# Will this change to a Trainium2 kernel pass its check?

The kernel runs 4 model parts in a row (lintf, samvit, mingru, tinystar) on the 8 cores of one Trainium2 chip. It is written with Tile and Bass and kept as a source tree under src/, which a build step joins into one file. The check builds it, runs it in the instruction-level simulator with the race detector on, and compares the outputs with a reference. The source before the change passes.

## The change

~~~diff
--- a/src/common/consts.py
+++ b/src/common/consts.py
@@ -8,7 +8,6 @@
     ("const", "eps6", [P, 1], F32),
     ("const", "flag_state", [P, 1], F32),
     ("const", "flag_k", [P, 1], F32),
-    ("const", "flag_hidden", [P, 1], F32),
     ("const", "flag_sums", [P, 1], F32),
     ("const", "flag_normed", [P, 1], F32),
     ("const", "flag_z", [P, 1], F32),
--- a/src/mingru/own.py
+++ b/src/mingru/own.py
@@ -20,9 +20,10 @@
         chips[arm.logical // CORES] = chips.get(arm.logical // CORES, 0) + n
     assert len(set(chips.values())) == 1, chips
     return chips.popitem()[1]
+def prepare(k):
+    k.pool.tensor_copy(k.t["min_xs"][:].rearrange("p c k -> p k c"), k.t["sam_y"][:, 0:KT, :])
 def send(k):
     xs, recv = k.t["min_xs"], k.t["min_xr"]
-    k.pool.tensor_copy(xs[:].rearrange("p c k -> p k c"), k.t["sam_y"][:, 0:KT, :])
     for arm in k.tc.SwitchCoreId([POOL], n=128):
         rank = arm.logical % CORES
         for to in range(CORES):
--- a/src/schedule.py
+++ b/src/schedule.py
@@ -89,7 +89,7 @@
         s.holds(k.t["lin_rows0"])
 def samvit(k, take):
     exchange.pair_swap(k, "k", [(k.t["sam_k"][:, 1], k.t["sam_k"][:, 0])])
-    take(4, "flag_k")
+    take(7, "flag_k")
     with section(k, "sam_v") as s:
         project_in.values(k, s)
     exchange.pair_swap(k, "v", [(k.t["sam_v"][64:128, :], k.t["sam_v"][0:64, :])])
@@ -102,10 +102,8 @@
     first_half_mixed(k)
     loaded(k, "sam_wv", "sam_wq", "sam_wo")
     with section(k, "sam_attention") as s:
-        s.raises(k.t["flag_hidden"], s.dve)
         sam_second.attend(k, s, sam_attention.run(k, s))
     exchange.pair_swap(k, "hidden_in", [(k.t["sam_hp"][:], k.t["sam_ho"][:])])
-    take(2, "flag_hidden")
     tables.use(k, "gelu")
     with section(k, "sam_up_own") as s:
         sam_second.up(k, s, "o")
@@ -128,6 +126,7 @@
         between = []
         stats.normed(k, s, None, lambda: between.extend(lin_second.projected(k, s, 0)))
     exchange.all_gather(k, "normed", k.t["min_h"][:], k.t["min_sh"][:].rearrange(FLAT), "R p c -> S p R c")
+    own.prepare(k)
     take(2, "flag_normed", pause=1.5)
     with section(k, "lin_output0") as s:
         lin_second.output(k, s, 0, between[0], None)
@@ -141,9 +140,9 @@
     with section(k, "min_gates") as s:
         s.raises(k.t["flag_z"], s.dve)
         gates.run(k, s)
-    own.send(k)
     tables.use(k, "gelu")
     exchange.all_to_all(k, "z", k.t["min_z"][:], k.t["min_zs"][:].rearrange(FLAT), "R p (S c) -> S p R c")
+    own.send(k)
     take(6, "flag_z")
     own.receive(k)
     with section(k, "tin_pair_keys") as s:
@@ -151,7 +150,7 @@
     first_half_mlp(k)
     outputs.send(k, "y1")
     outputs.send(k, "y0", 0)
-    take(3)
+    take(2)
     outputs.store(k, "y1")
     outputs.store(k, "y0")
     loaded(k, "min_wo", *(f"min_{n}" for n in ("gate0", "gate1", "gate2", "down0", "down1")), "tin_wq", "tin_wkk", "tin_v", "tin_wo")
~~~

## Review

The change moves takes of flag_k from 4 to 7, drops the flag_hidden take, lowers the last take to 2, splits own.send into own.prepare and own.send, and moves own.send behind the z all_to_all. This read asks what src/schedule.py lines 1 to 80 say about take and its order.

~~~text
$ cat -n src/schedule.py | sed -n '1,80p'
1	from contextlib import ExitStack
2	from src import outputs, setup
3	from src.common import arena, consts, exchange, rows, tables, vectors
4	from src.common.kit import Kit
5	from src.common.ring import Ring
6	from src.common.section import loaded, section
7	from src.common.stream import Stream
8	from src.lintf import loads as lin_loads
9	from src.lintf import mix, norm_in, query, state
10	from src.lintf import plan as lin_plan
11	from src.lintf import second as lin_second
12	from src.mingru import gates, own, stats
13	from src.mingru import loads as min_loads
14	from src.mingru import plan as min_plan
15	from src.mingru import second as min_second
16	from src.samvit import attention as sam_attention
17	from src.samvit import bias as sam_bias
18	from src.samvit import loads as sam_loads
19	from src.samvit import plan as sam_plan
20	from src.samvit import project_in
21	from src.samvit import second as sam_second
22	from src.tinystar import attention as tin_attention
23	from src.tinystar import keys as tin_keys
24	from src.tinystar import loads as tin_loads
25	from src.tinystar import plan as tin_plan
26	from src.tinystar import queries
27	from src.tinystar import second as tin_second
28	SLOTS = 16
29	FLAT = "p a b -> p (a b)"
30	ORDER = [*range(16), 6, 7, 8, 9, 1, 11, 12, 13, 14, 2, 3]
31	PLANS = (consts.PLAN, vectors.PLAN, lin_plan.TENSORS, sam_plan.TENSORS, min_plan.TENSORS, tin_plan.TENSORS)
32	def run(tc, ins, outs):
33	    with ExitStack() as es:
34	        k = Kit(tc, ins, outs)
35	        es.enter_context(arena.placed(k, PLANS, SLOTS, min_plan.APART))
36	        k.gathers = outputs.gathers(k)
37	        es.enter_context(exchange.opened(k, k.gathers))
38	        es.enter_context(tc.manual_schedule())
39	        groups = [*lin_loads.loads(ins), *sam_loads.loads(ins), *min_loads.loads(ins), *tin_loads.loads(ins)]
40	        groups[15:15] = [tin_loads.past(ins, "k")]
41	        groups[24:24] = [tin_loads.past(ins, "v")]
42	        take = Stream(k, groups, ORDER).take
43	        setup.first(k, take)
44	        lintf(k, take)
45	        samvit(k, take)
46	        mingru(k, take)
47	        tinystar(k, take)
48	def lintf(k, take):
49	    with section(k, "lin_in") as s:
50	        s.raises(k.t["flag_state"], s.act, s.dve)
51	        state.run(k, s, norm_in.run(k, s, norm_in.stats(k, s)))
52	    exchange.all_gather(k, "state", k.t["lin_parts"][:], k.t["lin_part"][:].rearrange(FLAT), "R p c -> S p R c")
53	    take(6, "flag_state", pause=1)
54	    with section(k, "lin_q") as s:
55	        query.run(k, s)
56	    with section(k, "sam_bias_in") as s:
57	        sam_bias.prepare(k, s)
58	    vectors.load(k, "samvit", k.pool)
59	    vectors.load(k, "mingru", k.pool)
60	    setup.zeros(k)
61	    with section(k, "cols_lintf") as s:
62	        vectors.columns(k, s, "lintf", 2)
63	    k.filler = sam_bias.filler(k)
64	    loaded(k, "lin_wo", "lin_up0", "lin_up1", "lin_down0", "lin_down1", "sam_wk")
65	    with section(k, "lin_attend1") as s:
66	        x2 = lin_second.output(k, s, 1, *lin_second.projected(k, s, 1, mix.mixed(k, s, 1, mix.state(k, s))))
67	        ready = lin_second.normed(k, s, 1, *x2)
68	        tables.use(k, "gelu")
69	        ring = Ring(*lin_plan.REST[1]["ring"])
70	        sam_bias.collect(k, s, ring)
71	        m = lin_second.down(k, s, ring, 1, x2[0], lin_second.up(k, s, ring, ready))
72	        tables.use(k, "ln_exp")
73	        vectors.columns(k, s, "samvit", 3)
74	        s.raises(k.t["flag_k"], s.act)
75	        project_in.keys(k, s, project_in.normed(k, s, m))
76	def first_half_mixed(k):
77	    with section(k, "lin_mixed0") as s:
78	        mix.mixed(k, s, 0)
79	def first_half_norm(k):
80	    with section(k, "lin_norm0") as s:
~~~

Those lines gave a Stream built from groups and ORDER whose take is passed to each part, with taken counts per gate. This read asks what src/schedule.py, lines 76 to 155, runs around the changed takes and own.send.

~~~text
$ cat -n src/schedule.py | sed -n '76,155p'
76	def first_half_mixed(k):
77	    with section(k, "lin_mixed0") as s:
78	        mix.mixed(k, s, 0)
79	def first_half_norm(k):
80	    with section(k, "lin_norm0") as s:
81	        lin_second.normed(k, s, 0, None, None)
82	def first_half_mlp(k):
83	    with section(k, "lin_mlp0") as s:
84	        ring = Ring(*lin_plan.REST[0]["ring"])
85	        marks = lin_second.up(k, s, ring)
86	        tables.use(k, "ln_exp")
87	        m = lin_second.down(k, s, ring, 0, None, marks)
88	        rows.to_rows(k, s, k.t["lin_y0"], k.t["lin_rows0"][:], lin_plan.REST[0]["rows"], [m])
89	        s.holds(k.t["lin_rows0"])
90	def samvit(k, take):
91	    exchange.pair_swap(k, "k", [(k.t["sam_k"][:, 1], k.t["sam_k"][:, 0])])
92	    take(4, "flag_k")
93	    with section(k, "sam_v") as s:
94	        project_in.values(k, s)
95	    exchange.pair_swap(k, "v", [(k.t["sam_v"][64:128, :], k.t["sam_v"][0:64, :])])
96	    with section(k, "sam_q") as s:
97	        project_in.queries(k, s)
98	        rows.to_rows(k, s, k.t["lin_y1"], k.t["lin_rows1"][:], lin_plan.REST[1]["rows"])
99	        s.holds(k.t["lin_rows1"], k.t["lin_y1"])
100	    outputs.send(k, "y0", 1)
101	    vectors.load(k, "tinystar", k.pool)
102	    first_half_mixed(k)
103	    loaded(k, "sam_wv", "sam_wq", "sam_wo")
104	    with section(k, "sam_attention") as s:
105	        s.raises(k.t["flag_hidden"], s.dve)
106	        sam_second.attend(k, s, sam_attention.run(k, s))
107	    exchange.pair_swap(k, "hidden_in", [(k.t["sam_hp"][:], k.t["sam_ho"][:])])
108	    take(2, "flag_hidden")
109	    tables.use(k, "gelu")
110	    with section(k, "sam_up_own") as s:
111	        sam_second.up(k, s, "o")
112	    with section(k, "min_cols") as s:
113	        stats.half_bias(k, s, vectors.columns(k, s, "mingru", 0))
114	    loaded(k, "sam_up0", "sam_up1", "sam_down0", "sam_down1")
115	    with section(k, "sam_sums") as s:
116	        s.raises(k.t["flag_sums"], s.act)
117	        sam_second.sums(k, s)
118	    exchange.pair_swap(k, "sums", [(k.t["sam_recv"][:], k.t["sam_send"][:])])
119	    take(1, "flag_sums")
120	    with section(k, "sam_own") as s:
121	        sam_second.own(k, s)
122	    tables.use(k, "ln_exp")
123	def mingru(k, take):
124	    with section(k, "sam_finish") as s:
125	        sam_second.finish(k, s, 4)
126	    with section(k, "min_stats") as s:
127	        s.raises(k.t["flag_normed"], s.dve)
128	        between = []
129	        stats.normed(k, s, None, lambda: between.extend(lin_second.projected(k, s, 0)))
130	    exchange.all_gather(k, "normed", k.t["min_h"][:], k.t["min_sh"][:].rearrange(FLAT), "R p c -> S p R c")
131	    take(2, "flag_normed", pause=1.5)
132	    with section(k, "lin_output0") as s:
133	        lin_second.output(k, s, 0, between[0], None)
134	    first_half_norm(k)
135	    tables.use(k, "silu")
136	    with section(k, "tin_cols") as s:
137	        vectors.columns(k, s, "tinystar", 4)
138	    with section(k, "sam_rows") as s:
139	        rows.to_rows(k, s, k.t["sam_y"], k.t["sam_rows"][:], sam_plan.ROWS)
140	        s.holds(k.t["sam_y"], k.t["sam_rows"], k.t["ident"])
141	    with section(k, "min_gates") as s:
142	        s.raises(k.t["flag_z"], s.dve)
143	        gates.run(k, s)
144	    own.send(k)
145	    tables.use(k, "gelu")
146	    exchange.all_to_all(k, "z", k.t["min_z"][:], k.t["min_zs"][:].rearrange(FLAT), "R p (S c) -> S p R c")
147	    take(6, "flag_z")
148	    own.receive(k)
149	    with section(k, "tin_pair_keys") as s:
150	        tin_keys.pair_keys(k, s)
151	    first_half_mlp(k)
152	    outputs.send(k, "y1")
153	    outputs.send(k, "y0", 0)
154	    take(3)
155	    outputs.store(k, "y1")
~~~

The first lines of src/schedule.py left open how take turns a count and a flag into loads. This read asks how src/common/stream.py, as imported there, chooses groups, slots and the flag wait.

~~~text
$ cat -n src/common/stream.py | sed -n '1,70p'
1	from math import prod
2	from src.common.arena import SLOT
3	from src.common.kit import P
4	RUN = 1024
5	SEMS = 4
6	PATTERNS = {1: ("p (a) -> p a",), 2: ("p (a b) -> p a b",), 3: ("p (a b c) -> p a b c",)}
7	def whole(src, *shape):
8	    return [(lambda v: v, src)], shape
9	def strips(run, src, *shape):
10	    n = shape[-1]
11	    return [(lambda v, c=c: v[:, :, c : min(c + run, n)], src[:, :, c : min(c + run, n)]) for c in range(0, n, run)], shape
12	def cols(w, lo=0, hi=None, run=RUN):
13	    hi = w.shape[1] if hi is None else hi
14	    return strips(run, w[:, lo:hi].rearrange("(k p) n -> p k n", p=P), w.shape[0] // P, hi - lo)
15	def rows(w, lo, hi, run=RUN):
16	    return strips(run, w[lo * P : hi * P, :].rearrange("(k p) n -> p k n", p=P), hi - lo, w.shape[1])
17	def side_by_side(*ws):
18	    kk, n = ws[0].shape
19	    pieces = [(lambda v, i=i: v[:, :, i, :], w[:, :].rearrange("(k p) n -> p k n", p=P)) for i, w in enumerate(ws)]
20	    return pieces, (kk // P, len(ws), n)
21	class Stream:
22	    def __init__(self, k, groups, order):
23	        self.k, self.groups, self.order, self.next = k, list(groups), order, 0
24	        self.sems = [k.tc.alloc_semaphore(f"load{i}") for i in range(SEMS)]
25	        self.gates = k.tc.alloc_semaphore("gate")
26	    def load(self):
27	        k, i, group, sem = self.k, self.order[self.next], self.groups[self.next], self.sems[self.next % SEMS]
28	        slot, at, n, done = k.slots[i], 0, 0, {}
29	        with k.tc.tile_critical(name=f"load{self.next}", done=done):
30	            for name, (pieces, shape) in group:
31	                size = prod(shape)
32	                view = slot[:, at : at + size].rearrange(*PATTERNS[len(shape)], **dict(zip("abc", shape)))
33	                for select, src in pieces:
34	                    k.sp.dma_start(out=select(view), in_=src).then_inc(sem, 16)
35	                    n += 16
36	                k.w[name], k.slot_of[name] = view, slot
37	                at += size
38	            assert at <= SLOT, group
39	            done[(sem, n)] = [slot[:]]
40	        self.next += 1
41	    def gate(self, names, sent=False, pause=0):
42	        k, ts = self.k, [self.k.t[name][:] for name in names]
43	        with k.tc.tile_critical(name=f"gate{self.next}", done={(self.gates, 1): ts}):
44	            (k.sp.clobber_nop if sent else k.sp.keepalive_nop)([k.sp.lower_ap(t) for t in ts])
45	            if pause:
46	                k.sp.nop(cycle_cnt=int(pause * 1200))
47	            k.sp.nop().then_inc(self.gates, 1)
48	    def take(self, n, *names, sent=False, pause=0):
49	        if names:
50	            self.gate(names, sent, pause)
51	        for _ in range(n):
52	            self.load()
~~~

src/common/stream.py showed that take(n) issues the next n loads on k.sp, slot from ORDER, semaphore number next modulo SEMS, which is 4, after one gate if flag names are given. This read asks what setup.first takes before the first flagged take, so that load numbers can be counted.

~~~text
$ cat -n src/setup.py | sed -n '1,60p'
1	from concourse.bass import ds
2	from src.common import consts, mm, tables, vectors
3	from src.common.section import section
4	from src.samvit import bias as sam_bias
5	from src.tinystar import keys as tin_keys
6	def first(k, take):
7	    for name in vectors.ROWS:
8	        k.dve.memset(k.t[f"vec_{name}"][:], 0.0)
9	    vectors.load(k, "first", k.act)
10	    pid = k.sp.partition_id()
11	    for half in range(2):
12	        rows = k.ins["lintf_x"][ds(pid * 64 + half * 512, 64), :]
13	        k.sp.dma_start(out=k.t["lin_x"][half * 64 : half * 64 + 64, :], in_=rows)
14	    take(1)
15	    vectors.load(k, "lintf", k.sp)
16	    take(1)
17	    tables.use(k, "ln_exp")
18	    sam_bias.load(k, k.sp)
19	    take(1)
20	    with section(k, "consts") as s:
21	        consts.make(k, s)
22	    with section(k, "warm") as s:
23	        mm.idle(k, s, 14, 0)
24	        s.holds(k.banks[0])
25	    k.dve.memset(k.t["lin_v"][:, :, 128:129], 1.0)
26	    k.dve.memset(k.t["lin_sbd"][:], 0.0)
27	    k.pid = k.pool.partition_id()
28	    k.pool.memset(k.t["sam_q"][:], 0.0)
29	def zeros(k):
30	    with section(k, "masks") as s:
31	        tin_keys.masks(k, s)
~~~

The stream leaves the group numbers open. This read asks which groups src/lintf/loads.py returns, being the first list joined in src/schedule.py line 39.

~~~text
$ cat -n src/lintf/loads.py | sed -n '1,40p'
1	from src.common.stream import cols, rows
2	def loads(ins):
3	    yield [("lin_wk", cols(ins["lintf_w_k"])), ("lin_wv", cols(ins["lintf_w_v"]))]
4	    yield [("lin_wq", cols(ins["lintf_w_q"])), ("lin_wo", cols(ins["lintf_w_o"]))]
5	    for i in range(2):
6	        yield [(f"lin_up{i}", cols(ins["lintf_w_mup"], i * 1024, i * 1024 + 1024, run=(256, 1024)[i]))]
7	    for i in range(2):
8	        yield [(f"lin_down{i}", rows(ins["lintf_w_mdown"], i * 8, i * 8 + 8))]
~~~

This read asks which groups src/mingru/loads.py returns, being the third list joined in src/schedule.py line 39.

~~~text
$ cat -n src/mingru/loads.py | sed -n '1,40p'
1	from src.common.stream import cols, rows, side_by_side
2	def loads(ins):
3	    yield [("min_w3", side_by_side(*(ins["mingru_w_" + c] for c in "yuf")))]
4	    yield [("min_wo", rows(ins["mingru_w_o"], 0, 8))]
5	    for i in range(3):
6	        at = i * 512, i * 512 + 512
7	        yield [(f"min_gate{i}", cols(ins["mingru_w_mgate"], *at)), (f"min_up{i}", cols(ins["mingru_w_mup"], *at))]
8	    yield [("min_down0", rows(ins["mingru_w_mdown"], 0, 8, run=256))]
9	    yield [("min_down1", rows(ins["mingru_w_mdown"], 8, 12, run=256))]
~~~

The diff moves code of src/mingru/own.py. This read asks what send and receive do, which engines they use, and which semaphores and switches they hold.

~~~text
$ cat -n src/mingru/own.py | sed -n '1,60p'
1	from concourse.libnrt import ArmIdentity
2	from concourse.replica_groups import get_cc_xor_peer_info
3	from src.common.cores import CORES
4	from src.common.rank0 import POOL, transfer
5	from src.mingru.config import FIRST, KT, LAST, N, T
6	HAS = 64
7	def pieces(to):
8	    for at, n, column in ((to * FIRST, FIRST, 0), (T - 8 * LAST + to * LAST, LAST, FIRST)):
9	        end = at + n
10	        while at < end:
11	            m = min(end, at // HAS * HAS + HAS) - at
12	            yield at // HAS, at % HAS, column, m
13	            at, column = at + m, column + m
14	def increments(to):
15	    arms, chips = [ArmIdentity(i, n=128) for i in range(128)], {}
16	    for arm in arms:
17	        rank = arm.logical % CORES
18	        bits = get_cc_xor_peer_info(arm.logical, rank ^ to).peer_dma_mask.bit_count() if rank != to else 0
19	        n = sum(bits for has, *_ in pieces(to) if has == rank)
20	        chips[arm.logical // CORES] = chips.get(arm.logical // CORES, 0) + n
21	    assert len(set(chips.values())) == 1, chips
22	    return chips.popitem()[1]
23	def send(k):
24	    xs, recv = k.t["min_xs"], k.t["min_xr"]
25	    k.pool.tensor_copy(xs[:].rearrange("p c k -> p k c"), k.t["sam_y"][:, 0:KT, :])
26	    for arm in k.tc.SwitchCoreId([POOL], n=128):
27	        rank = arm.logical % CORES
28	        for to in range(CORES):
29	            for has, c, column, n in pieces(to):
30	                if has == rank != to:
31	                    peer = get_cc_xor_peer_info(arm.logical, rank ^ to)
32	                    transfer(k, "x", recv[:, column : column + n, :], xs[:, c : c + n, :], peer)
33	def receive(k):
34	    xs, recv, own = k.t["min_xs"], k.t["min_xr"], k.t["min_own"]
35	    for arm in k.tc.SwitchCoreId([POOL], n=128):
36	        rank = arm.logical % CORES
37	        k.cc.wait_inc(k.cc_sem["x"], increments(rank), acquire=[recv[:]])
38	        for has, c, column, n in pieces(rank):
39	            src = xs[:, c : c + n, :] if has == rank else recv[:, column : column + n, :]
40	            k.pool.tensor_copy(own[:, :, column : column + n], src.rearrange("p c k -> p k c"))
~~~

The moved send stands beside exchange.all_to_all of src/schedule.py line 146. This read asks how src/common/exchange.py orders its engines, semaphores and tiles.

~~~text
$ cat -n src/common/exchange.py | sed -n '1,80p'
1	from contextlib import contextmanager
2	from concourse import mybir
3	from concourse.replica_groups import get_hbm_peer
4	from src.common.cores import GROUPS
5	POOL = mybir.EngineType.Pool
6	BUFFERS = {
7	    "state": ("lin_parts",),
8	    "k": ("sam_k",),
9	    "v": ("sam_v",),
10	    "hidden_in": ("sam_hp",),
11	    "sums": ("sam_recv",),
12	    "normed": ("min_h",),
13	    "x": ("min_xr",),
14	    "z": ("min_z",),
15	    "step": ("tin_hh",),
16	    "step_sums": ("tin_parts",),
17	    "y3": ("tin_rows",),
18	}
19	@contextmanager
20	def opened(k, gathers):
21	    outs = [k.t[n][:] for names in BUFFERS.values() for n in names] + [g[:, :] for g in gathers.values()]
22	    names = [*BUFFERS, *gathers]
23	    with k.tc.collective(replica_groups=GROUPS, sems=len(names), shared_outs=outs) as cc:
24	        k.cc, k.cc_sem = cc, dict(zip(names, cc.sems))
25	        yield
26	def all_gather(k, name, dst, src, pattern):
27	    inc = k.cc.remote_dma_broadcast_einops(dst, src, remote_sem=k.cc_sem[name], repeat=pattern)
28	    k.cc.wait_inc(k.cc_sem[name], inc, acquire=[dst])
29	def all_to_all(k, name, dst, src, pattern):
30	    inc = k.cc.remote_dma_broadcast_einops(dst, src, remote_sem=k.cc_sem[name], rearrange=pattern)
31	    k.cc.wait_inc(k.cc_sem[name], inc, acquire=[dst])
32	def pair_swap(k, name, moves):
33	    sem = k.cc_sem[name]
34	    for arm in k.tc.SwitchCoreId([POOL], n=128):
35	        to = get_hbm_peer(arm.pa)
36	        for dst, src in moves:
37	            k.cc.remote_dma(dst, src, remote_sem=sem, pid=to.peer_pid, routing_id=to.peer_routing_id, dma_engine_mask=to.peer_dma_mask)
38	    k.cc.wait_inc(sem, 16 * len(moves), acquire=[dst for dst, _ in moves])
~~~

The takes moved relative to slot readers. This read asks how src/common/arena.py places the tiles and slots, and what SLOT and APART mean.

~~~text
$ cat -n src/common/arena.py | sed -n '1,80p'
1	from contextlib import contextmanager
2	from src.common.kit import BF, F32, P
3	PRIVATE = ("const", "recv", "keys")
4	SHARED = ("even", "odd")
5	SLOT = 4608
6	def size_of(shape, dtype):
7	    n = 4 if dtype == F32 else 2
8	    for s in shape[1:]:
9	        n *= s
10	    return (n + 31) // 32 * 32
11	def layout(plans, slots):
12	    end = {r: 0 for r in PRIVATE + SHARED}
13	    spots = {}
14	    for plan in plans:
15	        at = {r: end[r] if r in PRIVATE else 0 for r in end}
16	        for region, name, shape, dtype, *over in plan:
17	            assert name not in spots, name
18	            if over:
19	                spots[name] = spots[over[0]]
20	                continue
21	            spots[name] = (region, at[region])
22	            at[region] += size_of(shape, dtype)
23	        for r in end:
24	            end[r] = max(end[r], at[r])
25	    base, total = {}, slots * SLOT * 2
26	    for r in PRIVATE + SHARED:
27	        base[r], total = total, total + end[r]
28	    return {name: base[region] + at for name, (region, at) in spots.items()}, total
29	def check_apart(plans, spots, apart):
30	    size = {name: size_of(shape, dtype) for plan in plans for _, name, shape, dtype, *_ in plan}
31	    for ones, others in apart:
32	        for a in ones:
33	            for b in others:
34	                assert spots[a] + size[a] <= spots[b] or spots[b] + size[b] <= spots[a], (a, b)
35	@contextmanager
36	def placed(k, plans, slots, apart=()):
37	    nc = k.nc
38	    spots, total = layout(plans, slots)
39	    check_apart(plans, spots, apart)
40	    with nc.sbuf_tensor("arena", [P, total // 2], BF) as arena:
41	        base = nc.lookup_mloc(arena).addr
42	        for plan in plans:
43	            for _, name, shape, dtype, *_ in plan:
44	                k.t[name] = nc.alloc_sbuf_tensor_at(name, list(shape), dtype, offset=base + spots[name])
45	        k.slots = [nc.alloc_sbuf_tensor_at(f"slot{i}", [P, SLOT], BF, offset=base + i * SLOT * 2) for i in range(slots)]
46	        k.banks = [nc.alloc_psum_tensor(f"bank{i}", [P, 512], F32) for i in range(8)]
47	        yield
48	def bank(k, i, shape, dtype=F32, base=0):
49	    n = 1
50	    for s in shape[1:]:
51	        n *= s
52	    ap = k.banks[i][:, :]
53	    if dtype == BF:
54	        ap = ap.bitcast(BF)
55	    ap = ap[base : base + shape[0], 0:n]
56	    if len(shape) == 3:
57	        ap = ap.rearrange("p (a b) -> p a b", a=shape[1])
58	    return ap
~~~

The last reads gave load slots: ORDER sends load 24 to slot 14, while own.send's min_xs is now written before the gates. This grep asks for all lines of src/ that name min_xs, min_xr, flag_hidden, k.slots, APART, min_own or slot_of.

~~~text
$ grep -rnE 'min_xs|min_xr|flag_hidden|k\.slots|APART|min_own|slot_of' src
src/tinystar/queries.py:24:    s.holds(h, qs, q, k.t["swap"], k.t["ident"], k.t["vec_tinystar"], k.slot_of["tin_wq"], k.banks[plan.SWAP])
src/tinystar/queries.py:34:    s.holds(kn, vn, k.slot_of["tin_wkk"])
src/tinystar/attention.py:68:    s.holds(vn, rinv, mix, tmp, p, k.t["ones"], k.t["swap"], k.slot_of["tin_k"], *(k.banks[b] for b in (plan.MIX, plan.ACROSS)))
src/tinystar/keys.py:24:    s.holds(slot, k.slot_of[name])
src/tinystar/keys.py:27:    tail = pair_up(k, s, "tin_k", k.slot_of["lin_wk"])
src/tinystar/keys.py:33:        s.holds(k.t["tin_kt"], k.t["tin_tt"], k.t["ident"], k.slot_of["lin_wk"], *(k.banks[b] for b in banks))
src/tinystar/keys.py:47:    tail = pair_up(k, s, "tin_v", k.slot_of["tin_k"])
src/tinystar/second.py:14:    s.holds(y, mix, x2, x2b, hn, *(k.t["tin_" + n] for n in ("sq", "c", "t", "rstd")), k.slot_of["tin_wo"])
src/tinystar/second.py:25:    s.holds(k.t["tin_hh"], hid, part, k.t["ident"], k.t["vec_tinystar"], k.slot_of["tin_up0"])
src/samvit/project_in.py:15:    s.holds(h, k.t["ident"], k.t["vec_samvit"], k.slot_of["sam_wk"])
src/samvit/project_in.py:24:    s.holds(h, k.t["ident"], k.t["vec_samvit"], k.slot_of["sam_wv"])
src/samvit/project_in.py:30:    s.holds(h, q, k.t["ident"], k.t["vec_samvit"], k.slot_of["sam_wq"], k.banks[plan.Q])
src/samvit/second.py:14:    s.holds(y, mix, x2, x2b, h, *(k.t["sam_" + n] for n in ("sq", "c", "t", "rstd")), k.slot_of["sam_wo"])
src/samvit/second.py:20:    s.holds(h, hid, k.t["ident"], k.t["vec_samvit"], k.slot_of["sam_up0"], k.slot_of["sam_up1"])
src/samvit/second.py:25:    s.holds(k.t["sam_hid" + who], k.slot_of["sam_down0"], k.slot_of["sam_down1"])
src/schedule.py:35:        es.enter_context(arena.placed(k, PLANS, SLOTS, min_plan.APART))
src/schedule.py:105:        s.raises(k.t["flag_hidden"], s.dve)
src/schedule.py:108:    take(2, "flag_hidden")
src/common/section.py:42:    k.pool.keepalive_nop([k.pool.lower_ap(k.slot_of[name][:]) for name in names])
src/common/kit.py:13:        self.t, self.banks, self.w, self.slot_of, self.filler = {}, [], {}, {}, None
src/common/arena.py:45:        k.slots = [nc.alloc_sbuf_tensor_at(f"slot{i}", [P, SLOT], BF, offset=base + i * SLOT * 2) for i in range(slots)]
src/common/stream.py:28:        slot, at, n, done = k.slots[i], 0, 0, {}
src/common/stream.py:36:                k.w[name], k.slot_of[name] = view, slot
src/common/consts.py:11:    ("const", "flag_hidden", [P, 1], F32),
src/common/exchange.py:13:    "x": ("min_xr",),
src/mingru/gates.py:11:    s.holds(h, k.slot_of["min_w3"])
src/mingru/plan.py:4:    ("recv", "min_xr", [P, 40, 4], BF),
src/mingru/plan.py:5:    ("odd", "min_xs", [P, 64, 4], BF),
src/mingru/plan.py:11:    ("even", "min_own", [P, 4, 40], BF),
src/mingru/plan.py:31:APART = [(("lin_x2", "lin_hn", "lin_hid", "lin_y0"), ("min_own", "min_zs")), (("lin_x2", "lin_hn"), ("min_th", "min_feed", "min_side", "min_keep", "min_shut", "min_trail"))]
src/mingru/own.py:24:    xs, recv = k.t["min_xs"], k.t["min_xr"]
src/mingru/own.py:34:    xs, recv, own = k.t["min_xs"], k.t["min_xr"], k.t["min_own"]
src/mingru/second.py:20:    s.holds(z, own, x2, x2b, *(k.t["min_" + n] for n in ("sq", "t", "rstd", "hm")), k.slot_of["min_wo"])
src/mingru/second.py:39:    s.holds(h, act, hid, x2, y, *(k.slot_of[f"min_{n}"] for n in ("gate0", "gate1", "gate2", "down0", "down1")))
src/lintf/query.py:16:    s.holds(h, q, k.t["lin_min"], k.t["vec_lintf"], k.t["ident"], k.slot_of["lin_wq"], k.banks[plan.Q])
src/lintf/state.py:33:    s.holds(k.t["lin_h"], kk, v, part, tmp, k.t["vec_first"], k.t["ident"], k.slot_of["lin_wk"], *(k.banks[b] for b in (plan.K, plan.V, *plan.STATE)))
src/lintf/second.py:12:    s.holds(x, mix, k.t["ident"], k.t["vec_lintf"], k.slot_of["lin_wo"], k.banks[b["out"]])
src/lintf/second.py:28:    s.holds(h, hid, k.t["ident"], k.t["vec_lintf"], k.slot_of["lin_up0"], k.slot_of["lin_up1"])
src/lintf/second.py:35:    s.holds(hid, y, k.t["lin_x2"], k.t["ident"], k.t["vec_lintf"], k.slot_of["lin_down0"], k.slot_of["lin_down1"])
~~~

The groups' exact order is needed for slot numbers. This read asks for all lines of src/samvit/loads.py.

~~~text
$ cat -n src/samvit/loads.py | sed -n '1,12p'
1	from src.common.stream import cols, rows
2	def loads(ins):
3	    for w in "kvqo":
4	        yield [("sam_w" + w, cols(ins["samvit_w_" + w], run=384))]
5	    for i in range(2):
6	        yield [(f"sam_up{i}", cols(ins["samvit_w_up"], i * 768, i * 768 + 768, run=384))]
7	    for i in range(2):
8	        yield [(f"sam_down{i}", rows(ins["samvit_w_down"], i * 6, i * 6 + 6, run=384))]
~~~

loads.py confirmed the order k, v, q, o. own.prepare now reads sam_y before section sam_rows holds it; this read asks whether finish in src/samvit/second.py marks sam_y as done.

~~~text
$ cat -n src/samvit/second.py | sed -n '1,70p'
1	from src.common import gelu, mm, norm, project
2	from src.common.kit import OP
3	from src.common.ring import Ring
4	from src.samvit import plan
5	from src.samvit.config import EPS, FOLD, HT, KT, N, WIDTH
6	def attend(k, s, mixed):
7	    y, mix, x2, x2b, h = (k.t[n] for n in ("lin_y1", "sam_mix", "sam_x2", "sam_x2b", "sam_ho"))
8	    residual = lambda m: (k.t["ident"][:], y[:, FOLD[m], :])
9	    w = mm.column_blocks([k.w["sam_wo"]], KT)
10	    out, m = project.project(k, s, plan.OUT, w, lambda kt: mix[:, kt, :], KT, KT, N, "samvit_b_o", residual, ready=lambda kt: [mixed], idle=(2, plan.IDLE))
11	    xb, xf = project.split_sum(k, s, "sam", out, plan.OUT, [m])
12	    idle = (3, 4, plan.MLP[0])
13	    norm.feature_norm(k, s, "sam", x2[:], x2b[:], h, range(KT), WIDTH, EPS, "samvit_g_m", "samvit_b_m", plan.NORM_M, (xf, xb), idle)
14	    s.holds(y, mix, x2, x2b, h, *(k.t["sam_" + n] for n in ("sq", "c", "t", "rstd")), k.slot_of["sam_wo"])
15	    s.holds(*(k.t[n] for n in ("ident", "ones", EPS, "vec_samvit", "cols_samvit")))
16	def up(k, s, who):
17	    h, hid = k.t["sam_h" + who], k.t["sam_hid" + who]
18	    w = mm.column_blocks([k.w["sam_up0"], k.w["sam_up1"]], 6)
19	    ring = Ring(*plan.UP[who])
20	    s.holds(h, hid, k.t["ident"], k.t["vec_samvit"], k.slot_of["sam_up0"], k.slot_of["sam_up1"])
21	    marks = gelu.up(k, s, ring, lambda kt: h[:, kt, :], [None] * KT, w, KT, HT, N, "samvit_b_up", hid, per=4)
22	    mm.idle(k, s, 2 if who == "o" else 0, plan.IDLE)
23	    return marks
24	def down(k, s, who, ready, bias=None):
25	    s.holds(k.t["sam_hid" + who], k.slot_of["sam_down0"], k.slot_of["sam_down1"])
26	    w = mm.row_blocks([k.w["sam_down0"], k.w["sam_down1"]], 6)
27	    return gelu.down(k, s, Ring(*plan.DOWN[who]), k.t["sam_hid" + who], ready, w, HT, KT, N, bias, parts=2)
28	def sums(k, s):
29	    for lo, b, out, m in down(k, s, "p", up(k, s, "p")):
30	        s.act.copy(k.t["sam_send"][:, lo : lo + KT // 2, :], out, after=[m], last=[k.t["sam_send"], k.banks[b]])
31	def own(k, s):
32	    for lo, b, out, m in down(k, s, "o", [None] * HT, "samvit_b_down"):
33	        at = slice(lo, lo + KT // 2)
34	        s.dve.tensor_tensor(k.t["sam_own"][:, at, :], out, k.t["sam_x2"][:, at, :], OP.add, after=[m], last=[k.banks[b]])
35	    s.holds(k.t["sam_own"], k.t["sam_x2"], k.t["ident"], k.t["vec_samvit"])
36	def finish(k, s, first):
37	    y, own, recv = k.t["sam_y"], k.t["sam_own"], k.t["sam_recv"]
38	    marks = [s.dve.tensor_tensor(y[:, at, :], own[:, at, :], recv[:, at, :], OP.add) for at in (slice(0, first), slice(first, KT))]
39	    s.holds(y, own, recv)
40	    return marks[0]
~~~

Line 39 of src/samvit/second.py holds sam_y, so own.prepare's read is covered as far as done goes. The remaining question is whether the check finds any fault in the changed order of loads and sends.

## Verdict

1. The change moves loads 13 to 15 to flag_k, shifts each of loads 16, 18 and 24 one take earlier, fills min_xs from sam_y before the gates, and sends it after z.
2. Slots: by ORDER, loads 13 to 15 enter fresh slots. Load 16 enters slot 6 (sam_wk, project_in.py 15), load 18 slot 8 (sam_wq, line 30), load 24 slot 14 (min_w3, gates.py 11). Each old reader is earlier in the schedule and holds its slot. No reader lost its wait.
3. own.prepare: finish (second.py 39) holds sam_y.
4. Deadlock weighs most: on every core the z exchange, own.send and own.receive follow in this order; x counts are unchanged and min_xr is private, so no circular wait.
5. flag_hidden has three uses, all removed; const shrinks by 32 bytes. Open, small: the rest of consts.py and gates.py was not read.

Forecast: passes.

## The check

~~~text
tile_stack_lintf_samvit_mingru_tinystar.py: 50 modules, 1636 lines
Relative error of output 0 in the simulator: 2.576e-03
Relative error of output 1 in the simulator: 3.557e-03
Relative error of output 2 in the simulator: 4.569e-03
Relative error of output 3 in the simulator: 5.099e-03
1 passed
~~~

## What the pass rests on

The run passed with all four outputs inside tolerance. The order own.send before own.receive is the candidate for what the pass rests on. This grep asks what FIRST, LAST, N and T are, so that the sending and receiving cores in src/mingru/own.py can be listed.

~~~text
$ grep -rnE 'FIRST|LAST|^N|^T|KT|, N|CORES' src/mingru/config.py
1:T = 320
3:N = 40
4:FIRST, LAST = 28, 12
6:KT = 4
~~~

The lines of src/mingru/own.py put the wait on semaphore x in receive ahead of pool copies from min_xr. This read asks, in lib/concourse/tile.py, how a wait_inc treats later sends on its semaphore.

~~~text
$ cat -n lib/concourse/tile.py | sed -n '718,796p'
(library or docs, not printed)
~~~

src/mingru/config.py gave FIRST 28 and LAST 12, and lib/concourse/tile.py lines 766 to 767 ask that wait_inc come after the core's own transfers belonging to the arrivals it counts. With 64 columns per holder, rank 0 needs columns 224 to 236 from rank 3, rank 3 needs 84 to 112 from rank 1, and rank 1 needs 28 to 56 from rank 0. Does the run stop once receive stands ahead of send?

The safety of the moved send rests most on own.send still standing ahead of own.receive on Pool. The copies in own.receive that read min_xr stand on Pool and wait for the x arrivals, and manual_schedule, opened in src/schedule.py line 38 without engines=, keeps Pool in written order inside its region. With send behind receive, rank 0 waits for rank 3, rank 3 for rank 1 and rank 1 for rank 0, each before its own transfers are issued. The kernel should then deadlock in the run, with Pool waiting on the semaphore of x.

~~~diff
--- a/src/schedule.py
+++ b/src/schedule.py
@@ -142,9 +142,9 @@
         gates.run(k, s)
     tables.use(k, "gelu")
     exchange.all_to_all(k, "z", k.t["min_z"][:], k.t["min_zs"][:].rearrange(FLAT), "R p (S c) -> S p R c")
-    own.send(k)
     take(6, "flag_z")
     own.receive(k)
+    own.send(k)
     with section(k, "tin_pair_keys") as s:
         tin_keys.pair_keys(k, s)
     first_half_mlp(k)
~~~

Deadlock in the run is likely: the build likely accepts the order, and the simulator should stop with Pool of the cores waiting for the x semaphore, since no transfer of min_xs has been issued.

~~~text
tile_stack_lintf_samvit_mingru_tinystar.py: 50 modules, 1636 lines
E   concourse.bass_interp.DeadlockException: Deadlock detected!
Core 7 deadlocked waiting for Sem113 (collective_6_88), sem=0 is_ge 24 in I-2583:  PL TensorCopy deps=[I-274,I-256,I-275] wait:S[collective_6_88]>=24 out=[dt.bfloat16@timed_kernel/min_own_186_set:[[160, 128], [40, 4], [1, 28]]] in=[dt.bfloat16@timed_kernel/min_xr_179_set:[[160, 128], [1, 4], [4, 28]]]  layer=timed_kernel
Core 7 deadlocked waiting for Sem102 (lane_act), sem=63 is_ge 64 in I-3900
Core 7 deadlocked waiting for Sem101 (lane_pe), sem=81 is_ge 82 in I-3898
Core 7 deadlocked waiting for Sem142 (DMASW1_88), sem=0 is_ge 16 in I-19269:  SP EventSemaphore wait:S[Pool_sequencer_88]>=3 wait:S[DMASW1_88]>=16  layer=timed_kernel
Core 7 deadlocked waiting for Sem136 (Pool_88), sem=2 is_ge 6 in I-3882
(cores stuck: [0, 1, 2, 3, 4, 5, 6, 7]; every core's waits and its program are in check.log)
1 failed
~~~

## Why

In src/mingru/own.py the transfers of min_xs and the copies from min_xr both stand on Pool, and those copies wait for semaphore x. Rank 0 needs columns from rank 3, rank 3 from rank 1 and rank 1 from rank 0, so copies ahead of sends close a circle. The changed src/schedule.py keeps own.send ahead of own.receive and passed; with own.send moved behind take(6, "flag_z") and own.receive, all eight cores were stuck, core 7's Pool TensorCopy from min_xr waiting for collective_6_88, at 0, to reach 24. The runs do not isolate the moved loads, the dropped flag_hidden gate or the earlier copy of sam_y. In these versions the x exchange held with own.send ahead of own.receive, before or after the z exchange, and deadlocked with own.receive first.

Read before the verdict: src/schedule.py:1-80, src/schedule.py:76-155, src/common/stream.py:1-70, src/setup.py:1-60, src/lintf/loads.py:1-40, src/mingru/loads.py:1-40, src/mingru/own.py:1-60, src/common/exchange.py:1-80, src/common/arena.py:1-80, src/samvit/loads.py:1-12, src/samvit/second.py:1-70.
